# Will this change to a Trainium2 kernel pass its check?

The kernel runs 3 model parts in a row (nomic, lumina, bloom560) on the 8 cores of one Trainium2 chip. It is written with Tile and Bass and kept as a source tree under src/, which a build step joins into one file. The check builds it, runs it in the instruction-level simulator with the race detector on, and compares the outputs with a reference. The source before the change passes.

## The change

~~~diff
--- a/src/banks.py
+++ b/src/banks.py
@@ -13,7 +13,7 @@
     "r_glu0": Banks(2, 1, 1), "r_glu1": Banks(3, 1, 1), "r_glu2": Banks(4, 1, 1),
     "mix_out0": Banks(0, 1, 1), "mix_out1": Banks(1, 1, 1), "mix_out2": Banks(2, 1, 1),
     "acc": Banks(0, 3, 1), "acc_other": Banks(3, 3, 1), "glu": Banks(6, 1, 2), "glu2": Banks(3, 1, 1), "glu3": Banks(4, 1, 1),
-    "kt": Banks(3, 1, 2), "b_vec": Banks(0, 1, 1), "bq": Banks(0, 1, 1), "bv": Banks(1, 1, 1), "bs": Banks(2, 1, 1), "bn": Banks(3, 1, 1),
+    "kt": Banks(3, 1, 2), "b_fold": Banks(5, 1, 1), "b_vec": Banks(0, 1, 1), "bq": Banks(0, 1, 1), "bv": Banks(1, 1, 1), "bs": Banks(2, 1, 1), "bn": Banks(3, 1, 1),
     "bt": Banks(4, 1, 1), "bm": Banks(5, 1, 1), "stat": Banks(6, 1, 2),
 }
 
--- a/src/bloom560/attend.py
+++ b/src/bloom560/attend.py
@@ -6,31 +6,39 @@
     exchange.all_gather(tc, every[:], first[:], "R p c n -> S p R c n")
     return every[:, 0]
 def project_heads(nc, arena, consts, x, ahead):
-    h = arena.tile("b_h", [P, CHUNKS, TOKENS], BF)
-    norm.layer_norm(nc, arena, consts, "b_ln1", x, CHUNKS, TOKENS, EPS, ahead.vecs["g_a"], ahead.vecs["b_a"], h[:], False)
+    cen = norm.centered(nc, arena, consts, "b_ln1", x, CHUNKS, TOKENS)
+    gained = arena.tile("b_ln1_gain", [P, CHUNKS, TOKENS], BF)
+    nc.vector.tensor_tensor(gained[:], cen[:], norm.wide(ahead.vecs["g_a"], TOKENS), ALU.mult)
+    rstd = norm.inverse_deviation(nc, arena, consts, "b_ln1", cen, EPS)
     ps = arena.bank("bq", [P, 2, TOKENS])
     for i in range(2):
-        project.accumulate(nc, ps[:, i, :], ((ahead.wqkv[:, i, c, :], h[:, c, :]) for c in range(CHUNKS)))
-    pv = arena.bank("bv", [TOKENS, P])
-    project.accumulate(nc, pv[:], ((h[:, c, :], ahead.wqkv[:, 2, c, :]) for c in range(CHUNKS)))
+        project.accumulate(nc, ps[:, i, :], ((ahead.wqkv[:, i, c, :], gained[:, c, :]) for c in range(CHUNKS)))
+    qk = arena.tile("b_qk", [P, 2, TOKENS], F32)
+    nc.vector.tensor_tensor(qk[:], ps[:], rstd[:].unsqueeze(1).to_broadcast([P, 2, TOKENS]), ALU.mult)
     for i in range(HEADS):
         rows = slice(64 * i, 64 * i + 64)
         spots = ahead.qblk[rows].rearrange("p (g n) -> p g n", g=GROUPS)[:, :, i :: ROWS + 2]
-        q = ps[rows, 0, :].rearrange("p (g i) -> p g i", g=GROUPS)
-        nc.vector.tensor_scalar(spots, q, ahead.vecs["b_q"][rows], None, ALU.add)
+        nc.vector.tensor_scalar(spots, qk[rows, 0, :].rearrange("p (g i) -> p g i", g=GROUPS), ahead.bqk[rows, 0:1], None, ALU.add)
     new_k = arena.tile("b_newk", [P, TOKENS], BF)
-    nc.vector.tensor_scalar(new_k[:], ps[:, 1, :], ahead.vecs["b_k"], None, ALU.add)
-    new_v = arena.tile("b_newv", [TOKENS, P], BF)
-    nc.vector.tensor_tensor(new_v[:], pv[:], ahead.bv[:], ALU.add)
-    xb = arena.tile("b_xb", [P, CHUNKS, TOKENS], F32)
-    nc.vector.tensor_tensor(xb[:], x, ahead.vecs["b_o"].unsqueeze(2).to_broadcast([P, CHUNKS, TOKENS]), ALU.add)
-    return new_k, new_v, xb
+    nc.vector.tensor_scalar(new_k[:], qk[:, 1, :], ahead.bqk[:, 1:2], None, ALU.add)
+    def values():
+        h = arena.tile("b_h", [P, CHUNKS, TOKENS], BF)
+        nc.vector.tensor_tensor(gained[:], gained[:], rstd[:].unsqueeze(1).to_broadcast([P, CHUNKS, TOKENS]), ALU.mult)
+        nc.vector.tensor_tensor(h[:], gained[:], norm.wide(ahead.vecs["b_a"], TOKENS), ALU.add)
+        pv = arena.bank("bv", [TOKENS, P])
+        project.accumulate(nc, pv[:], ((h[:, c, :], ahead.wqkv[:, 2, c, :]) for c in range(CHUNKS)))
+        new_v = arena.tile("b_newv", [TOKENS, P], BF)
+        nc.vector.tensor_tensor(new_v[:], pv[:], ahead.bv[:], ALU.add)
+        xb = arena.tile("b_xb", [P, CHUNKS, TOKENS], F32)
+        nc.vector.tensor_tensor(xb[:], x, norm.wide(ahead.vecs["b_o"], TOKENS), ALU.add)
+        return new_v, xb
+    return new_k, values
 def _groups(nc, out, held, moving):
     for i in range(TOKENS // GROUPS):
         for g in range(GROUPS):
             b = g * GROUPS + i
             nc.tensor.matmul(out[ROWS * g : ROWS * (g + 1)], held(b), moving(b), start=i == 0, stop=i == TOKENS // GROUPS - 1)
-def attend(nc, tc, arena, consts, ahead, new_k, new_v):
+def attend(nc, tc, arena, consts, ahead, new_k, values):
     past, new = arena.bank("bs", [P, PAST]), arena.bank("bn", [P, 1])
     q = lambda b: ahead.qblk[:, b * ROWS : (b + 1) * ROWS]
     _groups(nc, past, q, lambda b: ahead.kt[:, b, :])
@@ -43,6 +51,7 @@
     nc.vector.reduce_max(neg, s[:], AX.X, negate=True)
     p = arena.tile("b_p", [P, PAST + 1], BF)
     nc.scalar.activation(p[:], s[:], ACT.Exp, bias=neg, accum_out=total)
+    new_v, xb = values()
     pt = arena.bank("bt", [P, PARTS, P], BF)
     for c in range(PARTS):
         nc.tensor.transpose(pt[:, c, :], p[:, c * P : (c + 1) * P], consts.ident)
@@ -71,5 +80,5 @@
     nc.vector.tensor_copy(mine[:], turned[:])
     every = arena.tile("b_mixall", [P, 8, TOKENS], BF)
     exchange.all_gather(tc, every[:], mine[:], "R p n -> S p R n")
-    return every
+    return every, xb
 
--- a/src/bloom560/inputs.py
+++ b/src/bloom560/inputs.py
@@ -2,7 +2,7 @@
 from src.bloom560.cache import positions
 from src.bloom560.config import CHUNKS, DIM, GROUPS, HEADS, HID_TILES, PARTS, PAST, ROWS, TOKENS
 from src.bloom560.plan import SELECT
-from src.common import vectors
+from src.common import project, vectors
 from src.common.kinds import ALU, BF, F32, P
 def _select():
     r = np.arange(P)
@@ -56,4 +56,21 @@
         ps = arena.bank("b_vec", [P, 1])
         nc.tensor.matmul(ps[:], low[0:HEADS, P + TOKENS :], self.slope[:, 0:1], start=True, stop=True)
         nc.vector.tensor_scalar(self.alibi[:], self.alibi[:], ps[:], None, ALU.mult)
+        self.shifts = arena.tile("b_shifts", [P, 2, CHUNKS], BF)
+        for i, key in enumerate(("b_a", "b_m")):
+            nc.vector.tensor_copy(self.shifts[:, i, :], self.vecs[key])
+    def fold_qk(self, bank):
+        ps = self.arena.bank(bank, [P, 2])
+        for i in range(2):
+            project.accumulate(self.nc, ps[:, i : i + 1], ((self.wqkv[:, i, c, :], self.shifts[:, 0, c : c + 1]) for c in range(CHUNKS)))
+        self.bqk = self.arena.tile("b_bqk", [P, 2], F32)
+        for i, key in enumerate(("b_q", "b_k")):
+            self.nc.vector.tensor_tensor(self.bqk[:, i : i + 1], ps[:, i : i + 1], self.vecs[key], ALU.add)
+    def fold_up(self, bank):
+        ps = self.arena.bank(bank, [P, HID_TILES])
+        for j in range(HID_TILES):
+            cols = slice(j * P, (j + 1) * P)
+            project.accumulate(self.nc, ps[:, j : j + 1], ((self.up[:, c, cols], self.shifts[:, 1, c : c + 1]) for c in range(CHUNKS)))
+        self.bup = self.arena.tile("b_bup", [P, HID_TILES], F32)
+        self.nc.vector.tensor_tensor(self.bup[:], ps[:], self.vecs["b_up"], ALU.add)
 
--- a/src/bloom560/mlp.py
+++ b/src/bloom560/mlp.py
@@ -1,8 +1,6 @@
 from src.bloom560.config import CHUNKS, DIM, EPS, HID_TILES, TOKENS
 from src.common import exchange, norm, project
-from src.common.kinds import ACT, ALU, AX, BF, F32, GELU_SET, P
-def _wide(cols, chunks):
-    return cols.unsqueeze(2).to_broadcast([P, chunks, TOKENS])
+from src.common.kinds import ACT, ALU, BF, F32, GELU_SET, P
 def mix_out(nc, arena, consts, xb, mix, ahead):
     ps = arena.bank("bq", [P, CHUNKS, TOKENS])
     x2 = arena.tile("b_x2", [P, CHUNKS, TOKENS], F32)
@@ -10,37 +8,44 @@
         cols = slice(d * P, (d + 1) * P)
         project.accumulate(nc, ps[:, d, :], ((ahead.wo[r][:, cols], mix[:, r, :]) for r in range(CHUNKS)))
     nc.vector.tensor_tensor(x2[:], ps[:], xb[:], ALU.add)
-    h = arena.tile("b_h", [P, CHUNKS, TOKENS], BF)
-    norm.layer_norm(nc, arena, consts, "b_ln2", x2[:], CHUNKS, TOKENS, EPS, ahead.vecs["g_m"], ahead.vecs["b_m"], h[:])
+    cen = norm.centered(nc, arena, consts, "b_ln2", x2[:], CHUNKS, TOKENS)
+    gained = arena.tile("b_ln2_gain", [P, CHUNKS, TOKENS], BF)
+    nc.vector.tensor_tensor(gained[:], cen[:], norm.wide(ahead.vecs["g_m"], TOKENS), ALU.mult)
+    rstd = norm.inverse_deviation(nc, arena, consts, "b_ln2", cen, EPS)
     nc.scalar.preload_act_table_set(GELU_SET)
-    x2b = arena.tile("b_x2b", [P, CHUNKS, TOKENS], F32)
-    nc.vector.tensor_tensor(x2b[:], x2[:], _wide(ahead.vecs["b_down"], CHUNKS), ALU.add)
-    return x2b, h
-def mlp(nc, tc, arena, consts, x2b, h, ahead, out):
+    share = arena.tile("b_x2b", [P, CHUNKS, TOKENS], F32)
+    nc.vector.tensor_tensor(share[:], x2[:], norm.wide(ahead.vecs["b_down"], TOKENS), ALU.add)
+    nc.vector.tensor_scalar(share[:], share[:], 0.125, None, ALU.mult)
+    return share, gained, rstd
+def mlp(nc, tc, arena, consts, share, gained, rstd, ahead, out):
     ps = arena.bank("bs", [P, HID_TILES, TOKENS])
     hid = arena.tile("b_hid", [P, HID_TILES, TOKENS], BF)
     for j in range(HID_TILES):
         cols = slice(j * P, (j + 1) * P)
-        project.accumulate(nc, ps[:, j, :], ((ahead.up[:, c, cols], h[:, c, :]) for c in range(CHUNKS)))
+        project.accumulate(nc, ps[:, j, :], ((ahead.up[:, c, cols], gained[:, c, :]) for c in range(CHUNKS)))
     pre = arena.tile("b_pre", [P, HID_TILES, TOKENS], F32)
-    nc.vector.tensor_tensor(pre[:], ps[:], _wide(ahead.vecs["b_up"], HID_TILES), ALU.add)
+    nc.vector.tensor_tensor(pre[:], ps[:], rstd[:].unsqueeze(1).to_broadcast([P, HID_TILES, TOKENS]), ALU.mult)
+    nc.vector.tensor_tensor(pre[:], pre[:], norm.wide(ahead.bup[:], TOKENS), ALU.add)
     nc.scalar.activation(hid[:], pre[:], ACT.Gelu_apprx_tanh)
     ps = arena.bank("bq", [P, CHUNKS, TOKENS])
     for d in range(CHUNKS):
         cols = slice(d * P, (d + 1) * P)
         project.accumulate(nc, ps[:, d, :], ((ahead.down[:, j, cols], hid[:, j, :]) for j in range(HID_TILES)))
     part = arena.tile("b_part", [P, CHUNKS, TOKENS], F32)
-    nc.vector.tensor_copy(part[:], ps[:])
-    parts = arena.tile("b_parts", [P, 8, CHUNKS, TOKENS], F32)
-    exchange.all_gather(tc, parts[:], part[:], "R p c n -> S p R c n")
-    total = arena.tile("b_sum", [P, CHUNKS, TOKENS], F32)
-    nc.vector.tensor_reduce(total[:], parts[:].rearrange("p r c n -> p c n r"), AX.X, ALU.add)
-    y = arena.tile("b_y", [P, CHUNKS, TOKENS], BF)
-    nc.vector.tensor_tensor(y[:], total[:], x2b[:], ALU.add)
-    nat = arena.bank("bt", [TOKENS, CHUNKS, P], BF)
-    for d in range(CHUNKS):
-        nc.tensor.transpose(nat[:, d, :], y[:, d, :], consts.ident)
+    nc.vector.tensor_tensor(part[:], ps[:], share[:], ALU.add)
+    parts = arena.tile("b_parts", [P, 8, CHUNKS * TOKENS], F32)
+    exchange.all_gather(tc, parts[:], part[:].rearrange("p c n -> p (c n)"), "R p n -> S p R n")
+    project.keep_warm(nc, arena, consts, "bm", 16)
+    for half in (4, 2):
+        nc.vector.tensor_tensor(parts[:, :half], parts[:, :half], parts[:, half : 2 * half], ALU.add)
+    y = arena.tile("b_y", [P, CHUNKS * TOKENS], BF)
+    nc.vector.tensor_tensor(y[:], parts[:, 0], parts[:, 1], ALU.add)
     last = arena.tile("b_out", [TOKENS, DIM], BF)
-    nc.vector.tensor_copy(last[:], nat[:].rearrange("b c n -> b (c n)"))
-    nc.sync.dma_start(out=out[:, :], in_=last[:])
+    half = CHUNKS // 2
+    for i, (bank, copy) in enumerate((("bt", nc.vector.tensor_copy), ("bn", nc.scalar.copy))):
+        nat = arena.bank(bank, [TOKENS, half, P], BF)
+        for d in range(half):
+            nc.tensor.transpose(nat[:, d, :], y[:, (i * half + d) * TOKENS : (i * half + d + 1) * TOKENS], consts.ident)
+        copy(last[:, i * half * P : (i + 1) * half * P], nat[:].rearrange("b c n -> b (c n)"))
+    nc.scalar.dma_start(out=out[:, :], in_=last[:])
 
--- a/src/bloom560/plan.py
+++ b/src/bloom560/plan.py
@@ -18,6 +18,10 @@
     Buf("b_pblk", PARTS * TOKENS * ROWS * 2, "l.ffn", "b.att"),
     Buf("b_x", 8 * CHUNKS * T2, "l.ffn", "b.ffn"),
     Buf("b_h", CHUNKS * T2, "b.in", "b.ffn"),
+    Buf("b_qk", 2 * T4, "b.in", "b.att"),
+    Buf("b_shifts", 2 * CHUNKS * 2, "l.ffn", "b.mix"),
+    Buf("b_bqk", 8, "l.ffn", "b.att"),
+    Buf("b_bup", HID_TILES * 4, "b.att", "b.ffn"),
     Buf("b_newk", T2, "b.in", "b.att"),
     Buf("b_newv", 256, "b.in", "b.att"),
     Buf("b_s", (PAST + 1) * 4, "b.att", "b.att"),
@@ -34,10 +38,9 @@
     Buf("b_hid", HID_TILES * T2, "b.ffn", "b.ffn"),
     Buf("b_part", CHUNKS * T4, "b.ffn", "b.ffn"),
     Buf("b_parts", 8 * CHUNKS * T4, "b.in", "b.ffn"),
-    Buf("b_sum", CHUNKS * T4, "b.ffn", "b.ffn"),
     Buf("b_y", CHUNKS * T2, "b.ffn", "b.ffn"),
     Buf("b_out", DIM * 2, "b.ffn", "b.ffn"),
-    *norm_bufs(Buf, "b_ln1", CHUNKS, TOKENS, "b.in", "b.in"),
-    *norm_bufs(Buf, "b_ln2", CHUNKS, TOKENS, "b.mix", "b.mix"),
+    *norm_bufs(Buf, "b_ln1", CHUNKS, TOKENS, "b.in", "b.att", False),
+    *norm_bufs(Buf, "b_ln2", CHUNKS, TOKENS, "b.mix", "b.ffn", True),
 ]
 
--- a/src/common/gather.py
+++ b/src/common/gather.py
@@ -35,14 +35,14 @@
     @staticmethod
     def first(nc):
         return 1 - (nc.sync.partition_id() + 7) // 8
-    def store(self, out, first):
-        sync = self.nc.sync
+    def store(self, out, first, start=0, end=None):
+        cols = slice(start, end or self.width)
         for r in range(8):
             if r == 0:
-                src = self._slot(0)
+                src = self._slot(0, cols)
             elif self.home is not None:
-                src = self.home[:, bass.ds(first * r, 1), :].squeeze(1)
+                src = self.home[:, bass.ds(first * r, 1), cols].squeeze(1)
             else:
-                src = self.every[bass.ds(first * r, 1), :, :].squeeze(0)
-            sync.dma_start(out=out[r * self.rows : (r + 1) * self.rows, :], in_=src)
+                src = self.every[bass.ds(first * r, 1), :, cols].squeeze(0)
+            self.nc.sync.dma_start(out=out[r * self.rows : (r + 1) * self.rows, cols], in_=src)
 
--- a/src/common/norm.py
+++ b/src/common/norm.py
@@ -1,4 +1,4 @@
-from src.common.kinds import ACT, ALU, BF, EXP_SET, F32, P
+from src.common.kinds import ACT, ALU, AX, BF, EXP_SET, F32, P
 def rsqrt(nc, arena, out, x, eps, scale=1.0):
     nc.scalar.activation(out, x, ACT.Ln, bias=arena.eps[eps][: x.shape[0]], scale=scale)
     nc.scalar.activation(out, out, ACT.Exp, scale=-0.5)
@@ -25,16 +25,22 @@
     return stats.close(eps, load)
 def row_bufs(make, tag, first, last):
     return [make(tag + "_bn", 2 * 3 * 6 * 4, first, last), make(tag + "_mv", 2 * 32, first, last)]
-def center_scale(nc, arena, consts, tag, x, chunks, n, eps, exact):
-    ones = consts.ones_f if exact else consts.ones_b
-    nc.scalar.preload_act_table_set(EXP_SET)
+def centered(nc, arena, consts, tag, x, chunks, n):
     total = arena.bank("stat", [P, n])
-    for c in range(chunks):
-        nc.tensor.matmul(total[:], ones[:], x[:, c, :], start=c == 0, stop=c == chunks - 1)
+    if x.dtype == F32:
+        part = arena.tile(tag + "_part", [P, n], F32)
+        nc.vector.tensor_reduce(part[:], x.rearrange("p c n -> p n c"), AX.X, ALU.add)
+        nc.tensor.matmul(total[:], consts.ones_f[:], part[:], start=True, stop=True)
+    else:
+        for c in range(chunks):
+            nc.tensor.matmul(total[:], consts.ones_b[:], x[:, c, :], start=c == 0, stop=c == chunks - 1)
     mean = arena.tile(tag + "_mean", [P, n], F32)
     nc.vector.tensor_scalar_mul(mean[:], total[:], 1.0 / (chunks * P))
-    cen = arena.tile(tag + "_cen", [P, chunks, n], F32)
+    cen = arena.tile(tag + "_cen", [P, chunks, n], BF)
     nc.vector.tensor_tensor(cen[:], x, mean[:].unsqueeze(1).to_broadcast([P, chunks, n]), ALU.subtract)
+    return cen
+def inverse_deviation(nc, arena, consts, tag, cen, eps):
+    _, chunks, n = cen.shape
     sq = arena.tile(tag + "_sq", [P, chunks, n], BF)
     nc.scalar.activation(sq[:], cen[:], ACT.Square)
     var = arena.bank("stat", [P, n])
@@ -42,18 +48,16 @@
         nc.tensor.matmul(var[:], consts.ones_b[:], sq[:, c, :], start=c == 0, stop=c == chunks - 1)
     rstd = arena.tile(tag + "_rstd", [P, n], F32)
     rsqrt(nc, arena, rstd[:], var[:], eps, 1.0 / (chunks * P))
-    return cen, rstd
-def layer_norm(nc, arena, consts, tag, x, chunks, n, eps, gain, bias, out, exact=True):
-    cen, rstd = center_scale(nc, arena, consts, tag, x, chunks, n, eps, exact)
-    wide = lambda ap: ap.unsqueeze(2).to_broadcast([P, chunks, n])
-    nc.vector.tensor_tensor(cen[:], cen[:], rstd[:].unsqueeze(1).to_broadcast([P, chunks, n]), ALU.mult)
-    nc.vector.tensor_tensor(cen[:], cen[:], wide(gain), ALU.mult)
-    nc.vector.tensor_tensor(out, cen[:], wide(bias), ALU.add)
-def norm_bufs(make, tag, chunks, n, first, last):
+    return rstd
+def wide(cols, n):
+    return cols.unsqueeze(2).to_broadcast([P, cols.shape[1], n])
+def norm_bufs(make, tag, chunks, n, first, last, exact):
     return [
+        *([make(tag + "_part", n * 4, first, last)] if exact else []),
         make(tag + "_mean", n * 4, first, last),
         make(tag + "_rstd", n * 4, first, last),
-        make(tag + "_cen", chunks * n * 4, first, last),
+        make(tag + "_cen", chunks * n * 2, first, last),
+        make(tag + "_gain", chunks * n * 2, first, last),
         make(tag + "_sq", chunks * n * 2, first, last),
     ]
 
--- a/src/lumina/mlp.py
+++ b/src/lumina/mlp.py
@@ -1,5 +1,5 @@
 from src.common import glu, partner
-from src.common.kinds import ALU, BF, P
+from src.common.kinds import ALU, BF, EXP_SET, P
 from src.lumina.config import BLOCK, DIM, HID_CORE, LAG
 OWN, OTHER = slice(0, BLOCK), slice(BLOCK, 2 * BLOCK)
 def swap_tokens(tc, both):
@@ -12,6 +12,7 @@
     nc.vector.tensor_copy(part[:, 0:768], other[:, 0:768])
     nc.scalar.copy(part[:, 768:DIM], other[:, 768:DIM])
     partner.swap(tc, "l_part", theirs[:], part[:])
+    nc.scalar.preload_act_table_set(EXP_SET)
     wait()
     tile = home()
     y = tile[:, 0]
--- a/src/schedule.py
+++ b/src/schedule.py
@@ -142,8 +142,11 @@
             6: lambda: b_ahead.prepare(consts),
             12: lambda: b_ahead.load_pages(stream, ins),
         }
+        def wait():
+            cache.turn(nc, consts, 0, "kt")
+            b_ahead.fold_qk("b_fold")
         home = lambda: arena.tile("l_gather", [P, 8, l_config.DIM], BF)
-        steps = l_mlp.mlp(nc, tc, arena, consts, x2, both, pages, gate_m, hooks, lambda: cache.turn(nc, consts, 0, "kt"), home)
+        steps = l_mlp.mlp(nc, tc, arena, consts, x2, both, pages, gate_m, hooks, wait, home)
         home, y = next(steps)
         first, copied = l_output.first_tokens(nc, arena, consts, y)
     with scope("b_in"):
@@ -158,15 +161,16 @@
         for part, first_row in zip(n_out, (n_config.SKIP, 0)):
             part.store(outs[0][first_row : first_row + 8 * part.rows, :], first)
     with scope("b_in"):
-        *new, xb = b_attend.project_heads(nc, arena, consts, x, b_ahead)
+        new = b_attend.project_heads(nc, arena, consts, x, b_ahead)
     with scope("b_att"):
-        mix = b_attend.attend(nc, tc, arena, consts, b_ahead, *new)
+        mix, xb = b_attend.attend(nc, tc, arena, consts, b_ahead, *new)
+        b_ahead.fold_up("bs")
     with scope("l_out"):
         l_out.send(mix[:], 896)
+        l_out.store(outs[1], first, 0, 896)
+        l_out.store(outs[1], first, 896)
     with scope("b_mix"):
-        x2, h = b_mlp.mix_out(nc, arena, consts, xb, mix, b_ahead)
+        normed = b_mlp.mix_out(nc, arena, consts, xb, mix, b_ahead)
     with scope("b_ffn"):
-        b_mlp.mlp(nc, tc, arena, consts, x2, h, b_ahead, outs[2])
-    with scope("l_out"):
-        l_out.store(outs[1], first)
+        b_mlp.mlp(nc, tc, arena, consts, *normed, b_ahead, outs[2])
 
~~~

## Review

The diff adds a bank b_fold at Banks(5, 1, 1) in src/banks.py and reuses bs, bn and bt in new orders. Which other names in src/banks.py lie on PSUM bank 5 and on banks 0 to 4?

~~~text
$ cat -n src/banks.py | sed -n '1,60p'
1	from src.common.arena import Banks
2	STAGES = ["n.in", "n.qkv", "n.att", "n.mix", "n.ffn", "n.ffn2", "n.ln2", "l.in", "n.rest", "l.qkv", "l.att", "l.mix", "l.ffn",
3	          "l.out", "b.in", "b.att", "b.mix", "b.ffn"]
4	BANKS = {
5	    "xt": Banks(0, 1, 4), "tab": Banks(6, 1, 2), "qk": Banks(2, 1, 2), "turn": Banks(4, 1, 2), "vec": Banks(6, 1, 1), "mod": Banks(7, 1, 1),
6	    **{f"{key}{i}": Banks(at, 1, 1) for key, places in (("ms", (0, 1)), ("qk", (2, 3, 6, 7)), ("turn", (4, 5)))
7	       for i, at in enumerate(places)},
8	    "score0": Banks(0, 2, 1), "score1": Banks(2, 2, 1), "st0": Banks(4, 1, 1), "st1": Banks(5, 1, 1),
9	    "mix0": Banks(6, 1, 1), "mix1": Banks(7, 1, 1),
10	    "acc6": Banks(0, 2, 1), **{f"{key}{h}": Banks(at + h, 1, 1) for key, at in (("n_sum", 0), ("r_sum", 2)) for h in range(2)},
11	    "turned": Banks(6, 1, 1), "turned_b": Banks(5, 1, 1),
12	    "l_turned0": Banks(5, 1, 1), "l_turned1": Banks(1, 1, 1), "n_glu": Banks(4, 1, 2),
13	    "r_glu0": Banks(2, 1, 1), "r_glu1": Banks(3, 1, 1), "r_glu2": Banks(4, 1, 1),
14	    "mix_out0": Banks(0, 1, 1), "mix_out1": Banks(1, 1, 1), "mix_out2": Banks(2, 1, 1),
15	    "acc": Banks(0, 3, 1), "acc_other": Banks(3, 3, 1), "glu": Banks(6, 1, 2), "glu2": Banks(3, 1, 1), "glu3": Banks(4, 1, 1),
16	    "kt": Banks(3, 1, 2), "b_vec": Banks(0, 1, 1), "bq": Banks(0, 1, 1), "bv": Banks(1, 1, 1), "bs": Banks(2, 1, 1), "bn": Banks(3, 1, 1),
17	    "bt": Banks(4, 1, 1), "bm": Banks(5, 1, 1), "stat": Banks(6, 1, 2),
18	}
~~~

Lines 15 and 16 of src/banks.py place acc_other at Banks(3, 3, 1), kt at Banks(3, 1, 2), and the changed table puts b_fold at bank 5, likely inside acc_other; how names share a bank was not shown. The diff's wait() runs inside src/lumina/mlp.py. Does the wait there come after the last read of acc_other, or before a tile that stays live?

~~~text
$ cat -n src/lumina/mlp.py | sed -n '1,60p'
1	from src.common import glu, partner
2	from src.common.kinds import ALU, BF, P
3	from src.lumina.config import BLOCK, DIM, HID_CORE, LAG
4	OWN, OTHER = slice(0, BLOCK), slice(BLOCK, 2 * BLOCK)
5	def swap_tokens(tc, both):
6	    partner.swap(tc, "l_h2", both[:, 1], both[:, 0])
7	def mlp(nc, tc, arena, consts, x2, both, blocks, gate, hooks, wait, home):
8	    own, other = arena.bank("acc", [P, DIM]), arena.bank("acc_other", [P, DIM])
9	    glu.run(nc, arena, "l", "glu", both[:], blocks, HID_CORE // glu.WIDE, [(other, OTHER, 1), (own, OWN, LAG)], DIM,
10	            hooks=hooks, close=False)
11	    part, theirs = arena.tile("l_part", [P, DIM], BF), arena.tile("l_parts", [P, DIM], BF)
12	    nc.vector.tensor_copy(part[:, 0:768], other[:, 0:768])
13	    nc.scalar.copy(part[:, 768:DIM], other[:, 768:DIM])
14	    partner.swap(tc, "l_part", theirs[:], part[:])
15	    wait()
16	    tile = home()
17	    y = tile[:, 0]
18	    for n0 in range(0, DIM, 512):
19	        cut = slice(n0, n0 + 512)
20	        nc.tensor.matmul(own[:, cut], consts.ident, theirs[:, cut], start=False, stop=True)
21	        nc.vector.tensor_tensor(own[:, cut], own[:, cut], gate[:, cut], ALU.mult)
22	        nc.vector.tensor_tensor(y[:, cut], own[:, cut], x2[:, cut], ALU.add)
23	        if n0 == 512:
24	            yield tile, y
~~~

The bank rules are still open: src/banks.py line 1 imports Banks from src.common.arena. How does that file hand out a bank and an SBUF tile?

~~~text
$ cat -n src/common/arena.py | sed -n '1,80p'
1	import random
2	from typing import NamedTuple
3	from src.common.kinds import BANK, F32
4	class Buf(NamedTuple):
5	    name: str
6	    nbytes: int
7	    first: str
8	    last: str
9	class Banks(NamedTuple):
10	    first: int
11	    size: int
12	    slots: int
13	def _place(spans, key):
14	    placed, top = [], 0
15	    for name, size, lo, hi in sorted(spans, key=key):
16	        spot = 0
17	        for start, end in sorted((s, s + n) for _, s, n, l, h in placed if l <= hi and h >= lo):
18	            if start - spot >= size:
19	                break
20	            spot = max(spot, end)
21	        placed.append((name, spot, size, lo, hi))
22	        top = max(top, spot + size)
23	    return {name: spot for name, spot, *_ in placed}, top
24	def layout(bufs, stages, limit, tries=400):
25	    when = {s: i for i, s in enumerate(stages)}
26	    spans = [(b.name, -(-b.nbytes // 64) * 64, when[b.first], when[b.last]) for b in bufs]
27	    assert len({s[0] for s in spans}) == len(spans) and all(lo <= hi for _, _, lo, hi in spans)
28	    noise = random.Random(0)
29	    for n in range(tries):
30	        weight = {s[0]: 1 + (noise.random() * 2 if n else 0) for s in spans}
31	        at, top = _place(spans, lambda s: (-s[1] * (s[3] - s[2] + 1) ** (n % 3 / 2) * weight[s[0]], s))
32	        if top <= limit:
33	            return at
34	    raise AssertionError(f"the plan does not fit in {limit} bytes")
35	class Arena:
36	    def __init__(self, tc, sbuf, psum, bufs, banks, stages):
37	        self.tc, self.nc, self._sbuf, self._psum = tc, tc.nc, sbuf, psum
38	        self.at = layout(bufs, stages, tc.nc.sbuf_bytes_remaining - 1024)
39	        self.banks, self.untaken = banks, {b.name for b in bufs}
40	        self.eps = {}
41	    def tile(self, name, shape, dtype, bufs=1):
42	        self.untaken.discard(name)
43	        return self._sbuf.tile(list(shape), dtype, name=name, tag=name, bufs=bufs, offset=self.at[name])
44	    def bank(self, name, shape, dtype=F32):
45	        first, size, slots = self.banks[name]
46	        return self._psum.tile(list(shape), dtype, name=name, tag=f"{name}_{size}", bufs=slots, offset=first * BANK)
47	    def check(self):
48	        assert not self.untaken, f"planned but not used: {sorted(self.untaken)}"
~~~

src/lumina/mlp.py lines 12 and 13 read other before wait() at line 15, so in program order b_fold comes after these reads of acc_other; own stays live on acc to line 22. arena.py lines 43 and 46 pass fixed offsets and a tag per name. The diff's hunk at 142 is in src/schedule.py: where do the hooks stand?

~~~text
$ cat -n src/schedule.py | sed -n '98,174p'
98	    with scope("n_ln2"):
99	        y = arena.tile("n_y", [P, n_config.DIM], BF)
100	        n_mix.last_norm(nc, arena, "n", acc[:, : n_config.DIM], x1, n_rows, y[:])
101	    with scope("l_in"):
102	        x = l_normed.normed_input(nc, tc, arena, consts, y)
103	        stream.hold(x[:])
104	    with scope("n_rest"):
105	        rest.activate()
106	        nc.scalar.preload_act_table_set(EXP_SET)
107	        ahead.fold.biases()
108	        rest.down()
109	        gate_a = l_mod.gate(nc, arena, own_mod.every, "a", l_config.GATE_A)
110	    with scope("l_qkv"):
111	        heads = l_qkv.Heads(nc, arena, consts, x, fold, ahead.tables)
112	    with tc.manual_schedule(engines={ENG.PE, ENG.Activation, ENG.DVE, ENG.Pool}):
113	        with scope("n_out"):
114	            n_out = [Gather(tc, "n_out_0", y)]
115	            n_out[0].keep()
116	            n_out[0].send(x[:])
117	        wo = l_weights.out_pages(stream, ins)
118	        pages = stream_mod.Pages(l_weights.mlp_pages(stream, ins))
119	        pages.load(1)
120	        cache = b_cache.Keys(arena, stream, ins["bloom560_k_past"])
121	        with scope("l_att"):
122	            recv, sent = l_attend.attend(nc, tc, arena, pipe, consts, heads)
123	    with scope("l_mix"):
124	        total = l_mix.Sum(nc, arena, recv, wo)
125	    with scope("l_mix"):
126	        x2, both = l_mix.run(nc, arena, consts, total, gate_a, y, ahead.scale_m, ahead.mod)
127	        l_mlp.swap_tokens(tc, both)
128	        stream.hold(both[:, 1])
129	        pages.load(2)
130	    with scope("b_ahead"), tc.issue_after(sent.ins):
131	        gate_m = l_mod.gate(nc, arena, own_mod.every, "m", l_config.GATE_M)
132	        cache.make()
133	        b_ahead = b_inputs.Ahead(nc, arena, ins, cache)
134	    with scope("l_ffn"):
135	        def finish_rest():
136	            n_out.append(Gather(tc, "n_out_1", rest.finish(n_rows)))
137	            n_out[1].keep()
138	            n_out[1].send(both[:, 1])
139	        hooks = {
140	            4: finish_rest,
141	            5: lambda: b_ahead.load(stream, ins),
142	            6: lambda: b_ahead.prepare(consts),
143	            12: lambda: b_ahead.load_pages(stream, ins),
144	        }
145	        home = lambda: arena.tile("l_gather", [P, 8, l_config.DIM], BF)
146	        steps = l_mlp.mlp(nc, tc, arena, consts, x2, both, pages, gate_m, hooks, lambda: cache.turn(nc, consts, 0, "kt"), home)
147	        home, y = next(steps)
148	        first, copied = l_output.first_tokens(nc, arena, consts, y)
149	    with scope("b_in"):
150	        x = b_attend.receive(nc, tc, arena, first)
151	        list(steps)
152	        cache.turn(nc, consts, 1, "kt")
153	    with scope("l_out"):
154	        l_out = Gather(tc, "l_out", None, home)
155	        l_out.send(x, 0, 896)
156	    with scope("n_out"), tc.issue_after(copied.ins):
157	        first = Gather.first(nc)
158	        for part, first_row in zip(n_out, (n_config.SKIP, 0)):
159	            part.store(outs[0][first_row : first_row + 8 * part.rows, :], first)
160	    with scope("b_in"):
161	        *new, xb = b_attend.project_heads(nc, arena, consts, x, b_ahead)
162	    with scope("b_att"):
163	        mix = b_attend.attend(nc, tc, arena, consts, b_ahead, *new)
164	    with scope("l_out"):
165	        l_out.send(mix[:], 896)
166	    with scope("b_mix"):
167	        x2, h = b_mlp.mix_out(nc, arena, consts, xb, mix, b_ahead)
168	    with scope("b_ffn"):
169	        b_mlp.mlp(nc, tc, arena, consts, x2, h, b_ahead, outs[2])
170	    with scope("l_out"):
171	        l_out.store(outs[1], first)
~~~

The call at src/lumina/mlp.py line 9 passes hooks to glu.run with close=False, and the diff's prepare and load_pages are hooks 6 and 12; wait() reads wqkv. Which banks does glu.run hold, when do hooks run, and what is left open on acc with close=False?

~~~text
$ cat -n src/common/glu.py | sed -n '1,60p'
1	from src.common.kinds import ACT, ALU, BF, P
2	WIDE = 512
3	TILES = WIDE // P
4	EARLY = 4
5	AHEAD = 2
6	def products(nc, ps, x, gate, up, cols, part=None):
7	    n, chunks = x.shape[3], x.shape[2]
8	    for i, w in enumerate((gate, up)):
9	        if part is None:
10	            out = ps[:, i, :].rearrange("p (s n) -> p s n", n=n)
11	            moving = [x[:, :, c, :] for c in range(chunks)]
12	        else:
13	            out = ps[:, i, part * n : (part + 1) * n]
14	            moving = [x[:, part, c, :] for c in range(chunks)]
15	        for c in range(chunks):
16	            nc.tensor.matmul(out, w[:, c, cols], moving[c], start=c == 0, stop=c == chunks - 1)
17	def activate(nc, arena, tag, ps, bufs):
18	    n = ps.shape[2]
19	    act = arena.tile(tag + "_act", [P, n], BF, bufs=2)
20	    hid = arena.tile(tag + "_hid", [P, n], BF, bufs=bufs)
21	    nc.scalar.activation(act[:], ps[:, 0, :], ACT.Silu)
22	    nc.vector.tensor_tensor(hid[:], act[:], ps[:, 1, :], ALU.mult)
23	    return hid
24	def down(nc, acc, hid, w, d, first, last):
25	    for n0 in range(0, d, 512):
26	        part = slice(n0, min(n0 + 512, d))
27	        nc.tensor.matmul(acc[:, part], hid, w[:, part], start=first, stop=last)
28	def run(nc, arena, tag, bank, x, blocks, count, accs, d, hooks=None, close=True):
29	    most = max(lag for *_, lag in accs)
30	    parts, n = x.shape[1], x.shape[1] * x.shape[3]
31	    made, total, hooks = [], TILES * count, hooks or {}
32	    early = EARLY if parts > 1 else 0
33	    for t in range(total + most):
34	        if t in hooks:
35	            hooks[t]()
36	        if t < total:
37	            blocks[min(t // TILES + AHEAD, count - 1)]
38	        for tiles, order in (((range(early), range(parts)),) if t == 0 and early else ((range(t, t + 1), (None,)),) if early <= t < total else ()):
39	            banks = {i: arena.bank(bank if i - tiles[0] < 2 else f"{bank}{i}", [P, 2, n]) for i in tiles}
40	            for part in order:
41	                for i, ps in banks.items():
42	                    gate, up, _ = blocks[i // TILES]
43	                    products(nc, ps, x, gate, up, slice(i % TILES * P, (i % TILES + 1) * P), part)
44	            for i, ps in banks.items():
45	                made.append((activate(nc, arena, tag, ps, most + 3), blocks[i // TILES][2][:, i % TILES, :]))
46	        for k, (acc, tokens, lag) in enumerate(accs):
47	            s = t - lag
48	            if 0 <= s < total:
49	                hid, w_i = made[s]
50	                down(nc, acc, hid[:, tokens], w_i, d, s == 0, s == total - 1 and (close or k < len(accs) - 1))
51	def bufs(make, tag, n, lag, first, last):
52	    return [make(tag + "_act", 2 * n * 2, first, last), make(tag + "_hid", (lag + 5) * n * 2, first, last)]
~~~

The diff's hunk in src/bloom560/inputs.py adds b_shifts, fold_qk and fold_up, which read wqkv, up and vecs. Where does this file load these tiles, and is the reading of vecs for b_a and b_m after their load?

~~~text
$ cat -n src/bloom560/inputs.py | sed -n '1,60p'
1	import numpy as np
2	from src.bloom560.cache import positions
3	from src.bloom560.config import CHUNKS, DIM, GROUPS, HEADS, HID_TILES, PARTS, PAST, ROWS, TOKENS
4	from src.bloom560.plan import SELECT
5	from src.common import vectors
6	from src.common.kinds import ALU, BF, F32, P
7	def _select():
8	    r = np.arange(P)
9	    used = r % ROWS < 2 * GROUPS
10	    own = (r[:, None] % 2 == np.arange(P)[None, :] // 64).astype(np.float32)
11	    seq = (used[:, None] & (r[:, None] // ROWS * 4 + r[:, None] % ROWS // 2 == np.arange(TOKENS)[None, :])).astype(np.float32)
12	    head = (r[:, None] == r[None, :] % 2).astype(np.float32)
13	    return np.concatenate([own, seq, head], axis=1)
14	def _wide(ins, key):
15	    return ins["bloom560_" + key].rearrange("(c p) n -> p c n", p=P)
16	class Ahead:
17	    def __init__(self, nc, arena, ins, keys):
18	        self.nc, self.arena = nc, arena
19	        get = lambda key: ins["bloom560_" + key]
20	        self.kt = keys.kt
21	        names = ("g_a", "b_a", "b_q", "b_k", "b_o", "g_m", "b_m", "b_up", "b_down")
22	        self.columns = vectors.Columns(nc, arena, "b_vec", [(k, get(k)) for k in names])
23	        row = lambda vec, rows: vec.rearrange("(a n) -> a n", a=1).squeeze(0).partition_broadcast(rows)
24	        self.bv = arena.tile("b_bv", [TOKENS, P], BF)
25	        nc.gpsimd.dma_start(out=self.bv[:], in_=row(get("b_v"), TOKENS))
26	        self.wide = arena.tile("b_sel_f", [P, SELECT], F32)
27	        nc.gpsimd.dma_start(out=self.wide[:], in_=nc.inline_tensor(_select(), name="b_select")[:, :])
28	        self.slope = arena.tile("b_slope", [HEADS, 16], BF)
29	        nc.gpsimd.dma_start(out=self.slope[:, 0:1], in_=get("slope").rearrange("(h a) -> h a", a=1))
30	        order = np.arange(PAST).reshape(P, PARTS).T.reshape(PAST)
31	        dist = nc.inline_tensor((order - PAST).astype(np.float32), name="b_dist")
32	        self.alibi = arena.tile("b_alibi", [P, PAST], F32)
33	        nc.gpsimd.dma_start(out=self.alibi[:], in_=row(dist, P))
34	        self.qblk = arena.tile("b_qblk", [P, TOKENS * ROWS], BF)
35	        self.pblk = arena.tile("b_pblk", [P, PARTS, TOKENS * ROWS], BF)
36	        nc.gpsimd.memset(self.qblk[:], 0.0)
37	        nc.gpsimd.memset(self.pblk[:], 0.0)
38	    def load(self, stream, ins):
39	        self.v = self.arena.tile("b_v", [P, TOKENS, HEADS, PARTS, 64], BF)
40	        flat, src = self.v[:].rearrange("p b h c e -> p b h (c e)"), positions(ins["bloom560_v_past"])
41	        stream.load(self.v, [(flat[:, :, h, :], src[:, :, h, :]) for h in range(HEADS)])
42	        self.wqkv = self.arena.tile("b_wqkv", [P, 3, CHUNKS, P], BF)
43	        stream.load(self.wqkv, [(self.wqkv[:, i], _wide(ins, "w_" + key)) for i, key in enumerate("qkv")])
44	    def load_pages(self, stream, ins):
45	        w_o = _wide(ins, "w_o")
46	        (first,) = stream.page(((6, DIM), w_o[:, 0:6, :]))
47	        last, self.up = stream.page(((2, DIM), w_o[:, 6:8, :]), ((CHUNKS, HID_TILES * P), _wide(ins, "w_up")))
48	        (self.down,) = stream.page(((HID_TILES, DIM), _wide(ins, "w_down")))
49	        self.wo = [first[:, c, :] for c in range(6)] + [last[:, c, :] for c in range(2)]
50	    def prepare(self, consts):
51	        nc, arena = self.nc, self.arena
52	        self.vecs = self.columns.turn(consts, "b_vec")
53	        low = arena.tile("b_sel", [P, SELECT], BF)
54	        nc.vector.tensor_copy(low[:], self.wide[:])
55	        self.own, self.seq = self.wide[:, 0:P], low[:, P : P + TOKENS]
56	        ps = arena.bank("b_vec", [P, 1])
57	        nc.tensor.matmul(ps[:], low[0:HEADS, P + TOKENS :], self.slope[:, 0:1], start=True, stop=True)
58	        nc.vector.tensor_scalar(self.alibi[:], self.alibi[:], ps[:], None, ALU.mult)
~~~

The diff's plan hunk adds b_qk, b_shifts, b_bqk and b_bup and lengthens the spans of the b_ln1 and b_ln2 buffers. The file src/bloom560/plan.py sets the stages of the others. Do the spans of b_xb and the norm buffers cover their readers after the change?

~~~text
$ cat -n src/bloom560/plan.py | sed -n '1,45p'
1	from src.bloom560.config import CHUNKS, DIM, HID_TILES, PARTS, PAST, ROWS, TOKENS
2	from src.common.arena import Buf
3	from src.common.norm import norm_bufs
4	T2, T4 = TOKENS * 2, TOKENS * 4
5	SELECT = 128 + TOKENS + 128
6	BUFS = [
7	    Buf("b_vec_rows", 256, "l.ffn", "b.in"),
8	    Buf("b_vec", 54 * 4, "l.ffn", "b.ffn"),
9	    Buf("b_bv", 256, "l.ffn", "b.att"),
10	    Buf("b_sel_f", SELECT * 4, "l.ffn", "b.att"),
11	    Buf("b_sel", SELECT * 2, "l.ffn", "b.att"),
12	    Buf("b_slope", 64, "l.ffn", "b.att"),
13	    Buf("b_alibi", PAST * 4, "l.ffn", "b.att"),
14	    Buf("b_v", TOKENS * 2 * PARTS * 64 * 2, "l.ffn", "b.att"),
15	    Buf("b_kt", TOKENS * PAST * 2, "l.ffn", "b.att"),
16	    Buf("b_wqkv", 3 * CHUNKS * 128 * 2, "l.ffn", "b.att"),
17	    Buf("b_qblk", TOKENS * ROWS * 2, "l.ffn", "b.att"),
18	    Buf("b_pblk", PARTS * TOKENS * ROWS * 2, "l.ffn", "b.att"),
19	    Buf("b_x", 8 * CHUNKS * T2, "l.ffn", "b.ffn"),
20	    Buf("b_h", CHUNKS * T2, "b.in", "b.ffn"),
21	    Buf("b_newk", T2, "b.in", "b.att"),
22	    Buf("b_newv", 256, "b.in", "b.att"),
23	    Buf("b_s", (PAST + 1) * 4, "b.att", "b.att"),
24	    Buf("b_p", (PAST + 1) * 2, "b.att", "b.att"),
25	    Buf("b_stats", 64, "b.att", "b.att"),
26	    Buf("b_pn", 2 * 128 * 2, "b.att", "b.att"),
27	    Buf("b_mixm", 256, "b.att", "b.att"),
28	    Buf("b_mixt", T2, "b.att", "b.mix"),
29	    Buf("b_mixall", 8 * T2, "l.ffn", "b.mix"),
30	    Buf("b_x2", CHUNKS * T4, "b.mix", "b.ffn"),
31	    Buf("b_xb", CHUNKS * T4, "b.in", "b.mix"),
32	    Buf("b_x2b", CHUNKS * T4, "b.mix", "b.ffn"),
33	    Buf("b_pre", HID_TILES * T4, "b.ffn", "b.ffn"),
34	    Buf("b_hid", HID_TILES * T2, "b.ffn", "b.ffn"),
35	    Buf("b_part", CHUNKS * T4, "b.ffn", "b.ffn"),
36	    Buf("b_parts", 8 * CHUNKS * T4, "b.in", "b.ffn"),
37	    Buf("b_sum", CHUNKS * T4, "b.ffn", "b.ffn"),
38	    Buf("b_y", CHUNKS * T2, "b.ffn", "b.ffn"),
39	    Buf("b_out", DIM * 2, "b.ffn", "b.ffn"),
40	    *norm_bufs(Buf, "b_ln1", CHUNKS, TOKENS, "b.in", "b.in"),
41	    *norm_bufs(Buf, "b_ln2", CHUNKS, TOKENS, "b.mix", "b.mix"),
42	]
~~~

glu.py lines 46 to 50 end acc_other by a stop, acc stays open to lumina/mlp.py line 20 in banks 0 to 2, so bank 5 is not in that group. src/schedule.py sends l_out at lines 155 and 165 and stores it at line 171; the store moves before b_mix. What does src/common/gather.py wait for?

~~~text
$ cat -n src/common/gather.py | sed -n '1,50p'
1	import concourse.bass as bass
2	from concourse.replica_groups import get_cc_xor_peer_info
3	from src.common.exchange import GROUP
4	from src.common.kinds import BF, ENG
5	def _route(core, node, xor):
6	    return get_cc_xor_peer_info(core, xor, node_id_4=node)
7	class Gather:
8	    def __init__(self, tc, name, tile, home=None):
9	        self.tc, self.nc, self.name, self.home = tc, tc.nc, name, home
10	        self.tile = tile if home is None else home[:, 0]
11	        self.rows, self.width = self.tile.shape
12	        self.every = self.nc.dram_tensor(name, [8, self.rows, self.width], BF) if home is None else None
13	    def _slot(self, r, cols=slice(None)):
14	        return self.home[:, r, cols] if self.home is not None else self.every[r][:, cols]
15	    def keep(self):
16	        self.nc.scalar.dma_start(out=self.every[0], in_=self.tile[:])
17	    def send(self, behind, first=0, end=None):
18	        pool, tc, cols = self.nc.gpsimd, self.tc, slice(first, end or self.width)
19	        outs = self.home[:, 1:, cols] if self.home is not None else self.every[:, :, cols]
20	        with (
21	            tc.issue_after(pool.keepalive_nop([pool.lower_ap(behind)]).ins),
22	            tc.collective(replica_groups=GROUP, shared_outs=[outs], sems=1, stream=(self.name, first)) as cc,
23	        ):
24	            (got,) = cc.sems
25	            for arm in tc.SwitchCoreId((ENG.Pool,), n=256):
26	                rank, node = arm.logical % 8, arm.node_id_4
27	                if rank:
28	                    to = _route(arm.logical, node, rank)
29	                    cc.remote_dma(self._slot(rank, cols), self.tile[:, cols], remote_sem=got, pid=to.peer_pid,
30	                                  routing_id=to.peer_routing_id, dma_engine_mask=to.peer_dma_mask)
31	                else:
32	                    cc.wait_entry_barrier(synchronizes=[])
33	                    masks = [_route(arm.logical + r, node, r).peer_dma_mask for r in range(1, 8)]
34	                    cc.wait_inc(got, sum(bin(m).count("1") for m in masks), acquire=[outs])
35	    @staticmethod
36	    def first(nc):
37	        return 1 - (nc.sync.partition_id() + 7) // 8
38	    def store(self, out, first):
39	        sync = self.nc.sync
40	        for r in range(8):
41	            if r == 0:
42	                src = self._slot(0)
43	            elif self.home is not None:
44	                src = self.home[:, bass.ds(first * r, 1), :].squeeze(1)
45	            else:
46	                src = self.every[bass.ds(first * r, 1), :, :].squeeze(0)
47	            sync.dma_start(out=out[r * self.rows : (r + 1) * self.rows, :], in_=src)
~~~

plan.py gives b_h, b_xb and b_newv spans from b.in through at least b.att, so values() inside attend stays within them. The diff calls values() around bank users in src/bloom560/attend.py. Are past on bs and new on bn read before another tile on the same bank is taken?

~~~text
$ cat -n src/bloom560/attend.py | sed -n '1,76p'
1	from src.bloom560.config import CHUNKS, EPS, GROUPS, HEADS, PARTS, PAST, ROWS, SCALE, TOKENS
2	from src.common import exchange, norm, project
3	from src.common.kinds import ACT, ALU, AX, BF, F32, P
4	def receive(nc, tc, arena, first):
5	    every = arena.tile("b_x", [P, 8, CHUNKS, TOKENS], BF)
6	    exchange.all_gather(tc, every[:], first[:], "R p c n -> S p R c n")
7	    return every[:, 0]
8	def project_heads(nc, arena, consts, x, ahead):
9	    h = arena.tile("b_h", [P, CHUNKS, TOKENS], BF)
10	    norm.layer_norm(nc, arena, consts, "b_ln1", x, CHUNKS, TOKENS, EPS, ahead.vecs["g_a"], ahead.vecs["b_a"], h[:], False)
11	    ps = arena.bank("bq", [P, 2, TOKENS])
12	    for i in range(2):
13	        project.accumulate(nc, ps[:, i, :], ((ahead.wqkv[:, i, c, :], h[:, c, :]) for c in range(CHUNKS)))
14	    pv = arena.bank("bv", [TOKENS, P])
15	    project.accumulate(nc, pv[:], ((h[:, c, :], ahead.wqkv[:, 2, c, :]) for c in range(CHUNKS)))
16	    for i in range(HEADS):
17	        rows = slice(64 * i, 64 * i + 64)
18	        spots = ahead.qblk[rows].rearrange("p (g n) -> p g n", g=GROUPS)[:, :, i :: ROWS + 2]
19	        q = ps[rows, 0, :].rearrange("p (g i) -> p g i", g=GROUPS)
20	        nc.vector.tensor_scalar(spots, q, ahead.vecs["b_q"][rows], None, ALU.add)
21	    new_k = arena.tile("b_newk", [P, TOKENS], BF)
22	    nc.vector.tensor_scalar(new_k[:], ps[:, 1, :], ahead.vecs["b_k"], None, ALU.add)
23	    new_v = arena.tile("b_newv", [TOKENS, P], BF)
24	    nc.vector.tensor_tensor(new_v[:], pv[:], ahead.bv[:], ALU.add)
25	    xb = arena.tile("b_xb", [P, CHUNKS, TOKENS], F32)
26	    nc.vector.tensor_tensor(xb[:], x, ahead.vecs["b_o"].unsqueeze(2).to_broadcast([P, CHUNKS, TOKENS]), ALU.add)
27	    return new_k, new_v, xb
28	def _groups(nc, out, held, moving):
29	    for i in range(TOKENS // GROUPS):
30	        for g in range(GROUPS):
31	            b = g * GROUPS + i
32	            nc.tensor.matmul(out[ROWS * g : ROWS * (g + 1)], held(b), moving(b), start=i == 0, stop=i == TOKENS // GROUPS - 1)
33	def attend(nc, tc, arena, consts, ahead, new_k, new_v):
34	    past, new = arena.bank("bs", [P, PAST]), arena.bank("bn", [P, 1])
35	    q = lambda b: ahead.qblk[:, b * ROWS : (b + 1) * ROWS]
36	    _groups(nc, past, q, lambda b: ahead.kt[:, b, :])
37	    _groups(nc, new, q, lambda b: new_k[:, b : b + 1])
38	    s = arena.tile("b_s", [P, PAST + 1], F32)
39	    nc.vector.scalar_tensor_tensor(s[:, :PAST], past[:], SCALE, ahead.alibi[:], ALU.mult, ALU.add)
40	    nc.vector.tensor_scalar(s[:, PAST:], new[:], SCALE, None, ALU.mult)
41	    stats = arena.tile("b_stats", [P, 16], F32)
42	    neg, total, inv = stats[:, 0:1], stats[:, 1:2], stats[:, 2:3]
43	    nc.vector.reduce_max(neg, s[:], AX.X, negate=True)
44	    p = arena.tile("b_p", [P, PAST + 1], BF)
45	    nc.scalar.activation(p[:], s[:], ACT.Exp, bias=neg, accum_out=total)
46	    pt = arena.bank("bt", [P, PARTS, P], BF)
47	    for c in range(PARTS):
48	        nc.tensor.transpose(pt[:, c, :], p[:, c * P : (c + 1) * P], consts.ident)
49	    spots = ahead.pblk[:].rearrange("p c (g n) -> p c g n", g=GROUPS)
50	    turned = pt[:].rearrange("p c (g r) -> p c g r", g=GROUPS)
51	    for h in range(HEADS):
52	        nc.vector.tensor_copy(spots[:, :, :, h :: ROWS + 2], turned[:, :, :, h : 2 * GROUPS : 2])
53	    nc.vector.reciprocal(inv, total)
54	    pn = arena.tile("b_pn", [P, 2, P], BF)
55	    nc.vector.tensor_scalar(pn[:, 0, :TOKENS], ahead.seq, p[:, PAST:], None, ALU.mult)
56	    pnt = arena.bank("bn", [TOKENS, P], BF)
57	    nc.tensor.transpose(pnt[:], pn[:, 0, :TOKENS], consts.ident)
58	    nc.vector.tensor_copy(pn[:TOKENS, 1, :], pnt[:])
59	    mix = arena.bank("bm", [P, HEADS, 64])
60	    nc.tensor.matmul(mix[:], pn[:TOKENS, 1, :], new_v[:].rearrange("b (h e) -> b h e", h=HEADS), start=True, stop=False)
61	    for n in range(PARTS * TOKENS):
62	        g, c, i = n % GROUPS, n // GROUPS % PARTS, n // (GROUPS * PARTS)
63	        b = g * GROUPS + i
64	        nc.tensor.matmul(mix[ROWS * g : ROWS * (g + 1)], ahead.pblk[:, c, b * ROWS : (b + 1) * ROWS], ahead.v[:, b, :, c, :],
65	                         start=False, stop=n >= PARTS * TOKENS - GROUPS)
66	    own = arena.tile("b_mixm", [P, P], BF)
67	    nc.vector.scalar_tensor_tensor(own[:], mix[:].rearrange("r h e -> r (h e)"), inv, ahead.own, ALU.mult, ALU.mult)
68	    turned = arena.bank("bv", [P, TOKENS])
69	    nc.tensor.matmul(turned[:], own[:], ahead.seq, start=True, stop=True)
70	    mine = arena.tile("b_mixt", [P, TOKENS], BF)
71	    nc.vector.tensor_copy(mine[:], turned[:])
72	    every = arena.tile("b_mixall", [P, 8, TOKENS], BF)
73	    exchange.all_gather(tc, every[:], mine[:], "R p n -> S p R n")
74	    return every
~~~

The diff drops b_sum and adds into b_parts in place after exchange.all_gather, while plan.py line 36 keeps b_parts from b.in to b.ffn. What does src/common/exchange.py count and wait for?

~~~text
$ cat -n src/common/exchange.py | sed -n '1,80p'
1	GROUP = [list(range(8))]
2	def _broadcast(tc, groups, **pattern):
3	    outs = [out for pairs in groups for out, _ in pairs]
4	    with tc.collective(replica_groups=GROUP, shared_outs=outs, sems=len(groups)) as cc:
5	        totals = [
6	            sum(cc.remote_dma_broadcast_einops(out, in_, remote_sem=got, **pattern) for out, in_ in pairs)
7	            for got, pairs in zip(cc.sems, groups)
8	        ]
9	        for got, total, pairs in zip(cc.sems, totals, groups):
10	            last = cc.wait_inc(got, total, acquire=[out for out, _ in pairs])
11	        return last
12	def all_to_all(tc, groups, pattern):
13	    return _broadcast(tc, groups, rearrange=pattern)
14	def all_gather(tc, out, in_, pattern):
15	    return _broadcast(tc, [[(out, in_)]], repeat=pattern)
~~~

The diff removes layer_norm and center_scale, changes the signature of norm_bufs, moves preload_act_table_set and calls keep_warm on bank bm. Which lines of src/ use these names, and does any caller remain on the old form? The grep also lists the users of l_turned0 and turned_b, both on bank 5, and of l_gather.

~~~text
$ grep -rnE 'layer_norm|center_scale|norm_bufs|keep_warm|EXP_SET|l_turned|turned_b|l_gather|"bm"|def accumulate|\.store\(' src
src/bloom560/mlp.py:14:    norm.layer_norm(nc, arena, consts, "b_ln2", x2[:], CHUNKS, TOKENS, EPS, ahead.vecs["g_m"], ahead.vecs["b_m"], h[:])
src/bloom560/mlp.py:35:    exchange.all_gather(tc, parts[:], part[:], "R p c n -> S p R c n")
src/bloom560/plan.py:3:from src.common.norm import norm_bufs
src/bloom560/plan.py:40:    *norm_bufs(Buf, "b_ln1", CHUNKS, TOKENS, "b.in", "b.in"),
src/bloom560/plan.py:41:    *norm_bufs(Buf, "b_ln2", CHUNKS, TOKENS, "b.mix", "b.mix"),
src/bloom560/attend.py:6:    exchange.all_gather(tc, every[:], first[:], "R p c n -> S p R c n")
src/bloom560/attend.py:10:    norm.layer_norm(nc, arena, consts, "b_ln1", x, CHUNKS, TOKENS, EPS, ahead.vecs["g_a"], ahead.vecs["b_a"], h[:], False)
src/bloom560/attend.py:59:    mix = arena.bank("bm", [P, HEADS, 64])
src/bloom560/attend.py:73:    exchange.all_gather(tc, every[:], mine[:], "R p n -> S p R n")
src/schedule.py:13:from src.common.kinds import BF, ENG, EXP_SET, P, SILU_SET
src/schedule.py:83:        x1t = n_mix.turned(nc, arena, consts, "n", hat, n_cols, ("turned", "turned_b"))
src/schedule.py:106:        nc.scalar.preload_act_table_set(EXP_SET)
src/schedule.py:145:        home = lambda: arena.tile("l_gather", [P, 8, l_config.DIM], BF)
src/schedule.py:159:            part.store(outs[0][first_row : first_row + 8 * part.rows, :], first)
src/schedule.py:171:        l_out.store(outs[1], first)
src/banks.py:11:    "turned": Banks(6, 1, 1), "turned_b": Banks(5, 1, 1),
src/banks.py:12:    "l_turned0": Banks(5, 1, 1), "l_turned1": Banks(1, 1, 1), "n_glu": Banks(4, 1, 2),
src/banks.py:17:    "bt": Banks(4, 1, 1), "bm": Banks(5, 1, 1), "stat": Banks(6, 1, 2),
src/common/norm.py:1:from src.common.kinds import ACT, ALU, BF, EXP_SET, F32, P
src/common/norm.py:19:            self.nc.scalar.preload_act_table_set(EXP_SET)
src/common/norm.py:28:def center_scale(nc, arena, consts, tag, x, chunks, n, eps, exact):
src/common/norm.py:30:    nc.scalar.preload_act_table_set(EXP_SET)
src/common/norm.py:46:def layer_norm(nc, arena, consts, tag, x, chunks, n, eps, gain, bias, out, exact=True):
src/common/norm.py:47:    cen, rstd = center_scale(nc, arena, consts, tag, x, chunks, n, eps, exact)
src/common/norm.py:52:def norm_bufs(make, tag, chunks, n, first, last):
src/common/kinds.py:10:EXP_SET = "natural_log_exp_and_others"
src/common/project.py:1:def accumulate(nc, ps, pairs):
src/common/project.py:11:def keep_warm(nc, arena, consts, bank, n, mats=4):
src/common/attention.py:2:from src.common.kinds import ACT, ALU, AX, BF, EXP_SET, F32, P
src/common/attention.py:117:            last = pipe.mark("vector", b.store(nc.vector, mix[good, : b.w], inv[good, : b.w]))
src/common/attention.py:121:        self.nc.scalar.preload_act_table_set(EXP_SET)
src/common/exchange.py:14:def all_gather(tc, out, in_, pattern):
src/nomic/qkv.py:59:        project.keep_warm(nc, self.arena, self.consts, "turn", 16, 1)
src/nomic/qkv.py:62:            project.keep_warm(nc, self.arena, self.consts, "turn", 4, 1)
src/lumina/mix.py:31:    project.keep_warm(nc, arena, consts, "l_turned0", 12)
src/lumina/mix.py:42:            transpose.tokens_to_features(nc, arena, consts, ("l_turned0", "l_turned1"), hat[:, part], h2[:, cols], scale[:, cols],
src/lumina/plan.py:41:    Buf("l_gather", 8 * DIM * 2, "l.out", "b.ffn"),
src/lumina/normed.py:17:    exchange.all_gather(tc, every[:], xn[:], "R p c n -> S p R c n")
src/lumina/modulation.py:42:        exchange.all_gather(tc, every[:, :, :], row[:], "R c p -> S R c p")
~~~

The grep shows layer_norm used in bloom560 attend.py line 10 and mlp.py line 14, norm_bufs in bloom560/plan.py, each replaced. It shows project.py lines 1 and 11; attend.py lines 39 and 40 read bs and bn before reuse, line 67 reads bm. Does accumulate accept the one-column folds, and what does keep_warm write and read?

~~~text
$ cat -n src/common/project.py | sed -n '1,30p'
1	def accumulate(nc, ps, pairs):
2	    pairs = list(pairs)
3	    for i, (lhsT, rhs) in enumerate(pairs):
4	        last = nc.tensor.matmul(ps, lhsT, rhs, start=i == 0, stop=i == len(pairs) - 1)
5	    return last
6	def evacuate(nc, i, out, ps):
7	    if i % 2:
8	        nc.scalar.copy(out, ps)
9	    else:
10	        nc.vector.tensor_copy(out, ps)
11	def keep_warm(nc, arena, consts, bank, n, mats=4):
12	    ps = arena.bank(bank, [128, 128 * mats])
13	    for _ in range(n):
14	        nc.tensor.matmul(ps[:], consts.ident, consts.low[:, :mats].rearrange("p m n -> p (m n)"), start=True, stop=True)
~~~

accumulate in project.py lines 1 to 5 takes one-column pairs, and keep_warm at lines 11 to 14 writes its bank with start=True and reads consts.ident and consts.low, whose span was not shown. Still open are the fit of the SBUF layout and the lifetime of consts.low. How does the whole check of the changed kernel come out?

## Verdict

1. The change folds the norm biases into b_bqk and b_bup, moves the value projection behind Exp, stores l_out earlier and sums b_parts in place. 2. Bank 5: acc_other covers banks 3 to 5 (banks.py 15), and lumina/mlp.py 12 and 13 read it before wait() at 15. The open group acc is in banks 0 to 2, b_fold outside it. 3. bs and bn are read at attend.py 39 and 40 before fold_up("bs"); bm is read at 67 before keep_warm. How the library waits between overlapping tags was not read; likely closed, as kt already follows acc_other. 4. Inputs: wqkv is loaded at hook 5, shifts made at hook 6, both before wait(). up shares its page with the last wo chunks (inputs.py 47), which mix_out needs anyway, so fold_up adds likely no cycle. 5. Spans: b_h, b_xb, b_newv and the changed b_ln1 and b_ln2 spans cover their new readers. 6. Store: gather.py 34 acquires the gathered columns on rank 0; both sends precede the stores in program order, and other cores read slot 0 (lines 37 and 44). 7. Values: rstd * W(g * cen) + W b equals the old product, and eight shares of 0.125 restore x2b. Rounding of cen to BF is likely within tolerance. 8. Open: the SBUF fit after a few small new buffers, and the lifetime of consts.low. The bank 5 hazard weighs most and likely comes out ordered.

Forecast: passes.

## The check

~~~text
tile_stack_nomic_lumina_bloom560.py: 45 modules, 1982 lines
Relative error of output 0 in the simulator: 3.917e-03
Relative error of output 1 in the simulator: 4.541e-03
Relative error of output 2 in the simulator: 6.202e-03
1 passed
~~~

## What the pass rests on

The run passed with relative errors 3.917e-03, 4.541e-03 and 6.202e-03, so the two open points, the SBUF fit and consts.low, did not fail. The bank of b_fold stays the weightiest choice. Which lines of lib/concourse/tile.py say how a tile at a fixed offset waits for an overlapping live tile?

~~~text
$ grep -rnE 'offset|overlap|[Rr]elease.*(slot|tile)|waiting for tile slot' lib/concourse/tile.py
(library or docs, not printed)
~~~

The hits in lib/concourse/tile.py did not show how overlapping slots are ordered; one of them, line 2735, names tile pool allocation and release in the Rust part. Which lines of docs/ describe tile slots at an explicit offset and their release?

~~~text
$ grep -rnE 'offset=|overlapping|slot.*(release|wait)|release.*(slot|tile)|last use' docs
(library or docs, not printed)
~~~

The grep pointed to docs/trainium-docs/programming-models/02-tile.md, line 48: tiles placed by offset may share bytes, and before a tile is first written Tile waits for the last use of every tile that was written before it on those bytes. That rule orders b_fold after acc_other. What does the page say, in lines 46 to 70, of overlapping tiles?

~~~text
$ cat -n docs/trainium-docs/programming-models/02-tile.md | sed -n '46,70p'
(library or docs, not printed)
~~~

The page says that Tile adds waits for overlapping offset tiles and that the compile stops at an instruction whose source tile and destination tile are two tiles sharing bytes. The early store of l_out gives a sharper test. Does the store from column 896 fail when it stands before the send that fills these columns?

The change stores l_out in two column ranges, and both stores stand after l_out.send(mix[:], 896) in src/schedule.py. That order lets the wait_inc of gather.py line 34, with acquire=[outs], guard the columns from 896 on. With the second store before the send, the rank 0 core reads slots 1 to 7 of l_gather there before any peer has written them. The first gather ends at column 896, so it fills none of these bytes. The read should find unwritten bytes or bytes of an earlier tensor.

~~~diff
--- a/src/schedule.py
+++ b/src/schedule.py
@@ -166,9 +166,9 @@
         mix, xb = b_attend.attend(nc, tc, arena, consts, b_ahead, *new)
         b_ahead.fold_up("bs")
     with scope("l_out"):
+        l_out.store(outs[1], first, 896)
         l_out.send(mix[:], 896)
         l_out.store(outs[1], first, 0, 896)
-        l_out.store(outs[1], first, 896)
     with scope("b_mix"):
         normed = b_mlp.mix_out(nc, arena, consts, xb, mix, b_ahead)
     with scope("b_ffn"):
~~~

Bad read: the kernel should build, then worker 1 (core 0) should stop in the simulator at the DMA of gather.py's store, with uninitialized or potentially conflicting bytes of l_gather, columns 896 and up. No deadlock is expected.

~~~text
tile_stack_nomic_lumina_bloom560.py: 45 modules, 1982 lines
E   concourse.bass_interp.WorkerFailure: Worker process crashed during simulation: 1 (exit code 1)
E   Worker 1 raised RuntimeError: Attempt to read data for sbuf tensor l_gather_5982 (id: 285) accessed memory that's potentially conflicting with
E     - l_h2both_3723 (debug: Some(OpDebugInfo(OpDebugInfoData { op_name: None, tensorizer_id: None, filename: Some("tile_stack_nomic_lumina_bloom560.py"), lineno: Some(58), bass_funcname: Some("common_arena__Arena.tile"), kernel_name: Some("test_tile_stack_nomic_lumina_bloom560:timed_kernel/l_mix"), 
E    [len(self.mem_ids) = 319]
E   caused by RuntimeError: in instruction I-6640: OpDebugInfo(OpDebugInfoData { op_name: None, tensorizer_id: None, filename: Some("tile_stack_nomic_lumina_bloom560.py"), lineno: Some(146), bass_funcname: Some("common_gather__Gather.store"), kernel_name: Some("test_tile_stack_nomic_lumina_bloom560:timed_kernel/l_out"), 
1 failed
~~~

## Why

In the changed src/schedule.py both stores of l_out follow l_out.send(mix[:], 896), whose wait_inc in src/common/gather.py names the gathered columns of l_gather in acquire=. With only the store from column 896 moved before that send, worker 1 failed in Gather.store: its read of l_gather met bytes potentially conflicting with l_h2both. The passing run and this failure bear out that order for those columns. They do not isolate the other changes: b_fold on bank 5, shared with acc_other; the SBUF layout; the folded biases; the in-place sum in b_parts. In these runs, storing the columns from 896 on before the send that gathers them failed, while storing them after it held, and the source before the change also stores them after it.

Read before the verdict: src/banks.py:1-60, src/lumina/mlp.py:1-60, src/common/arena.py:1-80, src/schedule.py:98-174, src/common/glu.py:1-60, src/bloom560/inputs.py:1-60, src/bloom560/plan.py:1-45, src/common/gather.py:1-50, src/bloom560/attend.py:1-76, src/common/exchange.py:1-80, src/common/project.py:1-30.
